# Will this change to a Trainium2 kernel pass its check?

The kernel runs 3 model parts in a row (beit, qwen317, starcoder3) on the 8 cores of one Trainium2 chip. It is written with Tile and Bass and kept as a source tree under src/, which a build step joins into one file. The check builds it, runs it in the instruction-level simulator with the race detector on, and compares the outputs with a reference. The source before the change passes.

## The change

~~~diff
--- a/src/beit/mlp.py
+++ b/src/beit/mlp.py
@@ -58,11 +58,12 @@
 def send(k, x, tiles, ends):
     for w in ends:
         k.nc.gpsimd.wait_ge(k.s.fw[w % 2], 2 * (w // 2) + 2)
-    exchange.scatter(k, x, tiles_of(k, "bgot", tiles), tiles_of(k, "bpart", tiles))
+    exchange.scatter(k, x, tiles_of(k, "bgot" if tiles[0] >= 3 else "blate", tiles), tiles_of(k, "bpart", tiles))
 def leave(k, at, x_in, tiles):
     t, n, o = k.t, at.n, own(k, tiles)
     for x in x_in:
         k.nc.tensor.wait_ge(k.s.got[x], 16)
-    sums = fold(k, n, [tiles_of(k, "bgot", (m,))[:, 0, :] for m in tiles], 8)
+    got = tiles_of(k, "bgot" if tiles[0] >= 3 else "blate", tiles)
+    sums = fold(k, n, [got[:, i, :] for i in range(len(tiles))], 8)
     return residual.add(k, at._replace(n=n + 1), n, sums, "ls_m", o.start, o.stop, t.by[:, o, :])
 
--- a/src/beit/plan.py
+++ b/src/beit/plan.py
@@ -11,14 +11,15 @@
     *stack(arena.BEIT_W, 0, 1, ("bqkv_w", [128, 3, 8, 128], BF), ("bo_w", [128, 1024], BF)),
     *stack(arena.BEIT_W + 8_192, 0, 4, ("bup_w", [128, 8, 512], BF), ("bdown_w", [128, 4, 1024], BF)),
     *stack(arena.ACTS, 0, 0, ("bx", [128, 5, 1024], BF), ("bh0", [128, 8, 640], BF), ("bxn", [128, 2, 1024], BF)),
-    *stack(arena.ACTS, 1, 5, ("bgot_r", [128, 3, 1024], BF)),
+    *stack(arena.ACTS, 1, 2, ("bgot_r", [128, 3, 1024], BF)),
+    *stack(6_144, 4, 7, ("blate", [128, 3, 1024], BF)),
     *stack(arena.ACTS + 6_144, 1, 2, ("bgot_l", [128, 2, 1024], BF)),
     *stack(arena.ACTS + 10_240, 1, 4, ("bhall_r", [128, 384, 8], BF)),
     *stack(arena.ACTS + 16_384, 1, 2, ("bhall_l", [128, 256, 8], BF)),
     *stack(arena.ACTS + 20_480, 1, 1, ("bpts", [128, 2, 640], BF), ("bmix", [128, 128], BF)),
     *stack(arena.ACTS + 24_576, 0, 4, ("bpart_r", [128, 3, 1024], BF)),
     *stack(arena.ACTS + 30_720, 0, 2, ("bpart_l", [128, 2, 1024], BF)),
-    *stack(arena.ACTS + 34_816, 0, 5, ("bxt", [128, 80, 8], F32)),
+    *stack(arena.ACTS + 34_816, 0, 7, ("bxt", [128, 80, 8], F32)),
     *stack(arena.ACTS + 37_376, 0, 4, ("bhs", [128, 80, 8], BF)),
     *stack(arena.ACTS + 38_656, 0, 1, ("bqkv", [128, 5, 384], BF), ("bqkt", [128, 3, 640], BF), ("bpos", [128, 2, 1152], BF), ("bp", [128, 2, 2, 640], BF)),
     *stack(arena.ACTS + 38_656, 2, 4, ("bhr", [128, 2, 512], BF), ("bhidt", [128, 2, 512], BF)),
@@ -51,6 +52,8 @@
     i = VECTORS.index(name)
     return (k.t.bvecf if f32 else k.t.bvec)[:, 8 * i:8 * i + 8]
 def tiles_of(k, name, tiles):
+    if name == "blate":
+        return k.t.blate[:]
     last = tiles[0] >= 3
     whole = getattr(k.t, f"{name}_{'l' if last else 'r'}")[:]
     size = whole.shape[1] // (2 if last else 3)
--- a/src/qwen317/plan.py
+++ b/src/qwen317/plan.py
@@ -15,7 +15,7 @@
            ("qp", [128, 4, 256], BF), ("qpts", [128, 2, 512], BF), ("qmix", [128, 2, 256], BF)),
     *stack(A + 62_720, 0, 3, ("qcg", [128, 2, 3, 128], F32), ("qsg", [128, 2, 3, 128], F32), ("qcs", [128, 2, 2, 64], BF), ("qg", [128, 2, 128], BF)),
     *stack(A + 62_720, 5, 9, ("qrows", [33, 3072], BF)),
-    *stack(6_400, 2, 3, ("qz", [128, 256, 8], BF)),
+    *stack(6_144, 2, 3, ("qz", [128, 256, 8], BF)),
     *stack(A + 42_752, 4, 5, ("qhall", [128, 256, 16], BF)),
     *stack(A + 50_944, 2, 5, ("qhs", [128, 32, 16], BF), ("qzs", [128, 32, 8], BF)),
     *stack(A + 52_480, 2, 6, ("qx", [128, 32, 16], F32)),
--- a/src/schedule.py
+++ b/src/schedule.py
@@ -25,8 +25,8 @@
             at = beit_front(k)
             at, turned = beit_handover(k, at)
             at, *before = qwen_attention(k, at, turned)
-            at, y0 = qwen_mlp(k, at, *before)
-            star_mlp(k, at, y0)
+            at = qwen_mlp(k, at, *before)
+            star_mlp(k, at)
             finish(k)
         with tc.If(nc.sync.partition_id() == 0):
             for i in range(2):
@@ -177,16 +177,13 @@
             if i == h == 0:
                 norm.table(k)
                 at = q_tok.enter_finish(k, at, 1, 14)
-                nc.gpsimd.wait_ge(s.got[14], 16)
-                b_mlp.send(k, 12, (0, 1, 2), [beit_down])
     at = q_mlp.down(k, at._replace(w=w + 2), 0, w + 1, 10)
     q_attn.send(k, 15, 0, (at.w - 2, at.w - 1))
-    at = b_mlp.leave(k, at, (12,), (0, 1, 2))
-    by_done, w = (s.nd, at.dve), at.w
+    nc.gpsimd.wait_ge(s.got[15], 16)
+    b_mlp.send(k, 12, (0, 1, 2), [beit_down])
+    w = at.w
     for h in range(2):
         q_mlp.block(k, w, w, 1, 0, h, 14)
-    at = rows(k, at, t.by[:], t.brows[:], by_done, (by_act, by_act))
-    y0 = (at.n - 2, at.n - 1)
     stream.issue(k, star.loads(k, 2, ((s.pw, 2 * w + 2),)))
     q_mlp.block(k, w + 1, w, 1, 1, 0, 14)
     norm.table(k)
@@ -202,12 +199,12 @@
     q_attn.send(k, 16, 1, (at.w - 2, at.w - 1))
     nc.gpsimd.wait_ge(s.pw, 2 * at.w)
     exchange.grant(k, 1)
-    return at, y0
+    return at
 def publish(k, x, y, out, ends):
     for n in ends:
         k.nc.gpsimd.wait_ge(k.s.fn[n % 4], n // 4 + 1)
     exchange.gather_rows(k, x, y[:, :].rearrange("(m r p) f -> m r p f", p=16, r=8), out)
-def star_mlp(k, at, y0):
+def star_mlp(k, at):
     nc, s, t = k.nc, k.s, k.t
     w = at.w
     for h in range(2):
@@ -228,7 +225,9 @@
     at = s_tok.arrive_finish(k, at, 1, 18)
     for i in (1, 2):
         at = s_mlp.down(k, at, 0, i, turned, 21 + i)
-    publish(k, 19, k.y[0], t.brows[:], y0)
+    at = b_mlp.leave(k, at, (12,), (0, 1, 2))
+    at = rows(k, at, t.by[:], t.brows[:], (s.nd, at.dve), (by_act, by_dve))
+    publish(k, 19, k.y[0], t.brows[:], (at.n - 2, at.n - 1))
     at = rows(k, at, t.qy[:], t.qrows[:32, :2048], y1_done, (by_act, by_dve))
     for n in (at.n - 4, at.n - 3):
         nc.scalar.wait_ge(s.fn[n % 4], n // 4 + 1)
--- a/src/starcoder3/plan.py
+++ b/src/starcoder3/plan.py
@@ -5,7 +5,7 @@
 A, Q = arena.ACTS, arena.QWEN_W
 ROWS = [
     *stack(14_848, 0, 9, ("srow", [1, 768], BF)),
-    *stack(6_144, 0, 9, ("pick", [33, 32], BF)),
+    *stack(17_664, 0, 9, ("pick", [33, 32], BF)),
     *stack(Q, 4, 7, ("sup0_w", [128, 16, 768], BF)),
     *stack(arena.BEIT_W + 12_288, 5, 7, ("sup1_w", [128, 8, 768], BF)),
     *stack(Q + 24_576, 6, 7, ("sdown_w", [128, 6, 3072], BF)),
~~~

## Review

The change moves bgot_r's MLP use to a new tile blate, delays the BEiT scatter and fold, and shifts qz and pick. This read of src/schedule.py is to show the order of engine calls around lines 1 to 80: where do the phases begin and which waits do they set?

~~~text
$ cat -n src/schedule.py | sed -n '1,80p'
1	from types import SimpleNamespace
2	from src.beit import attention as b_attn, mlp as b_mlp, plan as beit, qkv as b_qkv, residual as b_res
3	from src.common import arena, consts, exchange, norm, sems, stream, vectors
4	from src.common.evac import by_act, by_dve
5	from src.common.gains import merge, scale
6	from src.common.rows import rows
7	from src.common.stream import landed
8	from src.common.types import At, BF, F32
9	from src.common.warm import warm
10	from src.qwen317 import attention as q_attn, mlp as q_mlp, plan as qwen, qkv as q_qkv, tables, tokens as q_tok
11	from src.starcoder3 import mlp as s_mlp, plan as star, tokens as s_tok
12	def run(tc, ins, outs):
13	    nc = tc.nc
14	    base = -(-nc.sbuf_base // 32) * 32
15	    with nc.sbuf_tensor("arena", [128, arena.SBUF // 2], BF), nc.psum_tensor("psum", [128, 4096], F32) as psum:
16	        t = arena.place(nc, base, consts.ROWS + beit.ROWS + qwen.ROWS + star.ROWS)
17	        k = SimpleNamespace(tc=tc, nc=nc, ins=ins, outs=outs, s=sems.take(tc), t=t, psum=psum, load={}, dmas=0)
18	        k.y = [nc.dram_tensor(f"y{i}", list(outs[i].shape), BF) for i in range(2)]
19	        done = {(k.s.end, 4): [v[:] for n, v in vars(t).items() if n[:4] != "sout" and n not in star.UNDER_OUT] + [psum[:, :]]}
20	        done |= {(k.s.got[21], 16): [getattr(t, n)[:] for n in star.UNDER_OUT]}
21	        done |= {(k.s.got[19 + i], 16): [k.y[i][:, :]] for i in range(2)}
22	        done |= {(k.s.got[27 + i], 16): [getattr(t, f"sout{i}")[:]] for i in range(6)}
23	        with tc.tile_critical(name="layers", done=done):
24	            begin(k)
25	            at = beit_front(k)
26	            at, turned = beit_handover(k, at)
27	            at, *before = qwen_attention(k, at, turned)
28	            at, y0 = qwen_mlp(k, at, *before)
29	            star_mlp(k, at, y0)
30	            finish(k)
31	        with tc.If(nc.sync.partition_id() == 0):
32	            for i in range(2):
33	                nc.sync.dma_start(outs[i][:, :], k.y[i][:, :])
34	            for m in range(2):
35	                for i in range(3):
36	                    nc.sync.dma_start(outs[2][128 * m:128 * m + 128, 1024 * i:1024 * i + 1024], getattr(t, f"sout{3 * m + i}")[:])
37	def finish(k):
38	    nc, s = k.nc, k.s
39	    for x in range(33):
40	        if x not in (7, 9):
41	            nc.gpsimd.wait_ge(s.sent[x], 16)
42	    for c in range(2):
43	        nc.gpsimd.wait_ge(s.credit_sent[c], 16)
44	    for eng in (nc.tensor, nc.scalar, nc.vector, nc.gpsimd):
45	        eng.drain().then_inc(s.end, 1)
46	def begin(k):
47	    nc, s, t = k.nc, k.s, k.t
48	    stream.issue(k, beit.loads(k, 0))
49	    vectors.load(k, nc.scalar, s.vec, t.bvec, [f"beit_{n}" for n in beit.VECTORS[:2]])
50	    for i, n in enumerate("qkv"):
51	        nc.scalar.dma_start(t.bbias[:, i * 128:i * 128 + 128], k.ins[f"beit_b_{n}"][:].unsqueeze(0)).then_inc(s.vec, 16)
52	    norm.table(k)
53	    consts.build(k)
54	    nc.tensor.wait_ge(s.cp, 2)
55	    nc.tensor.wait_ge(s.cd, 6)
56	    warm(k, 0, 20)
57	    vectors.load(k, nc.gpsimd, s.vec2, t.bvec[:, 16:], [f"beit_{n}" for n in beit.VECTORS[2:]])
58	    nc.gpsimd.dma_start(t.brow[:], k.ins["beit_b_up"][:].unsqueeze(0)).then_inc(s.vec2, 16)
59	    vectors.load(k, nc.gpsimd, s.vec2, t.qvec, qwen.VECTORS)
60	    qwen.small(k, nc.gpsimd)
61	    nc.gpsimd.dma_start(t.srow[:], k.ins["starcoder3_b_up"][:].unsqueeze(0)).then_inc(s.vec2, 16)
62	    k.pid = nc.sync.partition_id()
63	    stream.issue(k, beit.loads(k, 1))
64	    stream.issue(k, qwen.loads(k, 0))
65	    stream.issue(k, beit.mlp_loads(k))
66	    stream.issue(k, qwen.loads(k, 1, (s.got[3], 16)))
67	    stream.issue(k, qwen.loads(k, 2, (s.got[8], 16)))
68	    stream.issue(k, qwen.loads(k, 3))
69	def beit_front(k):
70	    nc, s, t = k.nc, k.s, k.t
71	    at, turned = b_qkv.run(k, At())
72	    b_qkv.vectors(k)
73	    tables.vectors(k)
74	    at = b_res.start(k, at)
75	    nc.gpsimd.wait_ge(s.pn, at.n)
76	    exchange.grant(k, 0)
77	    nc.gpsimd.wait_ge(s.credit[0], 16)
78	    b_attn.ready(k, turned)
79	    return b_attn.run(k, at, (3, 4, 0, 1, 2), {3: (0, (3,)), 4: (1, (4,)), 2: (2, (0, 1, 2))}, {})
80	def beit_handover(k, at):
~~~

The lines show run() calling begin, beit_front, beit_handover, qwen_attention, qwen_mlp, star_mlp, finish inside one tile_critical. What do lines 80 to 159 of src/schedule.py do with exchanges before the MLP send?

~~~text
$ cat -n src/schedule.py | sed -n '80,159p'
80	def beit_handover(k, at):
81	    nc, s, t = k.nc, k.s, k.t
82	    last, rest, made, w, g = (3, 4), (0, 1, 2), [], t.qqkv_w, qwen.vec(k, "qwen317_g_a")
83	    for eng in (nc.scalar, nc.vector):
84	        eng.wait_ge(s.cd, 13)
85	        landed(k, eng, "qwq", "qwk", "qwv")
86	    scale(k, w, g, 8)
87	    at = b_mlp.enter_sum(k, at, (0, 1), last)
88	    warm(k, at.n, 2)
89	    at = b_mlp.enter_center(k, at, last)
90	    warm(k, at.n, 2)
91	    at, step = b_mlp.enter_finish(k, at, last)
92	    b_mlp.gather(k, 3, last, step)
93	    merge(k, w, 8, range(3))
94	    warm(k, at.n, 3)
95	    at = b_mlp.enter_sum(k, at, (2,), rest)
96	    warm(k, at.n, 3)
97	    nc.tensor.wait_ge(s.vec2, b_qkv.VEC2)
98	    at = b_mlp.enter_center(k, at, rest)
99	    warm(k, at.n, 2)
100	    made.append(at.n)
101	    at = b_mlp.up(k, at, 3, 3)
102	    at, step = b_mlp.enter_finish(k, at, rest)
103	    b_mlp.activate(k, 0, made[0])
104	    made.append(at.n)
105	    at = b_mlp.up(k, at, 4, 3)
106	    b_mlp.activate(k, 1, made[1])
107	    for i, m in enumerate(last):
108	        at = mlp_down(k, at, m, i, made[i], i)
109	        b_mlp.send(k, 5 + i, (m,), (at.w - 1,))
110	    b_mlp.gather(k, 4, rest, step)
111	    merge(k, w, 8, range(3, 8))
112	    tables.build(k)
113	    y = t.by[:, 48:, :]
114	    norm.table(k)
115	    warm(k, at.n, 4)
116	    at = b_mlp.leave(k, at, (5, 6), last)
117	    at = norm.rms_sum(k, at, y)
118	    warm(k, at.n, 4)
119	    at = q_tok.arrive(k, at, 8, y)
120	    for m in (0, 1):
121	        made.append(at.n)
122	        at = b_mlp.up(k, at, m, 4)
123	        b_mlp.activate(k, 2 + m, made[2 + m])
124	    at = mlp_down(k, at, 0, 2, made[2], 2)
125	    norm.table(k)
126	    n = at.n
127	    return b_mlp.turn(k, at, 3, made[3]), n
128	def mlp_down(k, at, m, i, made, sent):
129	    n = at.n
130	    at = b_mlp.turn(k, at, i, made)
131	    return b_mlp.down(k, at, m, i, n, sent)
132	def qwen_attention(k, at, turned):
133	    nc, s, t = k.nc, k.s, k.t
134	    u, before = at.soft, at.n - 1
135	    at = q_qkv.product(k, at, 0, 8)
136	    at = q_qkv.rotate(k, at, 0)
137	    at = b_mlp.down(k, at, 1, 3, turned, 2)
138	    warm(k, at.n, 4)
139	    for m in range(2):
140	        n = at.n
141	        if m == 1:
142	            at = q_qkv.product(k, at, 1, 8)
143	            at = q_qkv.rotate(k, at, 1)
144	            warm(k, at.n, 8)
145	            n = at.n
146	        at = q_qkv.turn(k, at, m)
147	        warm(k, at.n, 3)
148	        at = q_attn.score(k, at, m, n)
149	        warm(k, at.n, 6)
150	        at = q_attn.mix(k, at, m, u + 2 * m)
151	        warm(k, at.n, 2)
152	        n = at.n - 1
153	        if m == 1:
154	            at = q_tok.enter_sum(k, at, 0, 10)
155	        if m == 0:
156	            for eng in (nc.scalar, nc.vector):
157	                for x in (5, 6):
158	                    eng.wait_ge(s.sent[x], 16)
159	        at = q_attn.project(k, at, m, n, 10 + m)
~~~

The lines so far end inside qwen_attention. This read is to show the second half of src/schedule.py: in lines 160 to 239, where do exchange 12, leave, rows and publish stand before the change, and which waits surround them?

~~~text
$ cat -n src/schedule.py | sed -n '160,239p'
160	    done = (s.pw, 2 * at.w)
161	    at = q_tok.enter_finish(k, at, 0, 13)
162	    n = at.n
163	    at = b_mlp.up(k, at, 2, 4)
164	    b_mlp.activate(k, 4, n, before)
165	    at = mlp_down(k, at, 2, 4, n, 2)
166	    sent = at.w - 1
167	    return q_tok.enter_sum(k, at, 1, 11), done, sent
168	def qwen_mlp(k, at, attention_done, beit_down):
169	    nc, s, t = k.nc, k.s, k.t
170	    stream.issue(k, qwen.loads(k, 4, (s.got[13], 16)))
171	    stream.issue(k, star.loads(k, 0, (attention_done,)))
172	    stream.issue(k, star.loads(k, 1, ((s.got[15], 16),)))
173	    w = at.w
174	    for i in range(2):
175	        for h in range(2):
176	            q_mlp.block(k, w + i, w, 0, i, h, 13)
177	            if i == h == 0:
178	                norm.table(k)
179	                at = q_tok.enter_finish(k, at, 1, 14)
180	                nc.gpsimd.wait_ge(s.got[14], 16)
181	                b_mlp.send(k, 12, (0, 1, 2), [beit_down])
182	    at = q_mlp.down(k, at._replace(w=w + 2), 0, w + 1, 10)
183	    q_attn.send(k, 15, 0, (at.w - 2, at.w - 1))
184	    at = b_mlp.leave(k, at, (12,), (0, 1, 2))
185	    by_done, w = (s.nd, at.dve), at.w
186	    for h in range(2):
187	        q_mlp.block(k, w, w, 1, 0, h, 14)
188	    at = rows(k, at, t.by[:], t.brows[:], by_done, (by_act, by_act))
189	    y0 = (at.n - 2, at.n - 1)
190	    stream.issue(k, star.loads(k, 2, ((s.pw, 2 * w + 2),)))
191	    q_mlp.block(k, w + 1, w, 1, 1, 0, 14)
192	    norm.table(k)
193	    n = at.n
194	    at = s_tok.arrive_sum(k, q_tok.leave(k, at, 0, 15), 0, n)
195	    step = [at]
196	    def center():
197	        step[0] = s_tok.arrive_center(k, step[0], 0)
198	    q_mlp.block(k, w + 1, w, 1, 1, 1, 14, center)
199	    at = s_tok.arrive_finish(k, step[0]._replace(w=w + 2), 0, 17)
200	    stream.issue(k, star.loads(k, 3, ((s.pw, 2 * at.w), (s.got[17], 16))))
201	    at = q_mlp.down(k, at, 1, w + 1, 11)
202	    q_attn.send(k, 16, 1, (at.w - 2, at.w - 1))
203	    nc.gpsimd.wait_ge(s.pw, 2 * at.w)
204	    exchange.grant(k, 1)
205	    return at, y0
206	def publish(k, x, y, out, ends):
207	    for n in ends:
208	        k.nc.gpsimd.wait_ge(k.s.fn[n % 4], n // 4 + 1)
209	    exchange.gather_rows(k, x, y[:, :].rearrange("(m r p) f -> m r p f", p=16, r=8), out)
210	def star_mlp(k, at, y0):
211	    nc, s, t = k.nc, k.s, k.t
212	    w = at.w
213	    for h in range(2):
214	        s_mlp.block(k, w, 0, h, 17)
215	    turned = at.n
216	    at = s_mlp.turn(k, at._replace(w=w + 1), 0, w)
217	    norm.table(k)
218	    n = at.n
219	    at = s_tok.arrive_sum(k, q_tok.leave(k, at, 1, 16), 1, n)
220	    y1_done = (s.fn[n % 4], n // 4 + 1)
221	    for eng in (nc.scalar, nc.vector):
222	        for x in (15, 16):
223	            eng.wait_ge(s.sent[x], 16)
224	    nc.gpsimd.wait_ge(s.credit[1], 16)
225	    at = s_tok.arrive_center(k, at, 1)
226	    at = s_mlp.down(k, at, 0, 0, turned, 21)
227	    nc.gpsimd.wait_ge(s.sent[12], 16)
228	    at = s_tok.arrive_finish(k, at, 1, 18)
229	    for i in (1, 2):
230	        at = s_mlp.down(k, at, 0, i, turned, 21 + i)
231	    publish(k, 19, k.y[0], t.brows[:], y0)
232	    at = rows(k, at, t.qy[:], t.qrows[:32, :2048], y1_done, (by_act, by_dve))
233	    for n in (at.n - 4, at.n - 3):
234	        nc.scalar.wait_ge(s.fn[n % 4], n // 4 + 1)
235	    nc.scalar.copy(t.qrows[:32, 2048:], t.qrows[:32, :1024]).then_inc(s.res2, 1)
236	    publish(k, 20, k.y[1], t.qrows[:32, :2048], range(at.n - 4, at.n))
237	    w = at.w
238	    for h in range(2):
239	        s_mlp.block(k, w, 1, h, 18)
~~~

Lines 177 to 185 send 12 after got[14], then leave reads it before block 1; line 227 waits for sent[12]. The schedule lines did not show the bytes of the Starcoder tiles. This read of src/starcoder3/plan.py is to show each placement and load: which star tile lies on bpart_r or at the end of bxt?

~~~text
$ cat -n src/starcoder3/plan.py | sed -n '1,60p'
1	from src.common import arena
2	from src.common.arena import stack
3	from src.common.stream import by_features, by_rows
4	from src.common.types import BF, F32
5	A, Q = arena.ACTS, arena.QWEN_W
6	ROWS = [
7	    *stack(14_848, 0, 9, ("srow", [1, 768], BF)),
8	    *stack(6_144, 0, 9, ("pick", [33, 32], BF)),
9	    *stack(Q, 4, 7, ("sup0_w", [128, 16, 768], BF)),
10	    *stack(arena.BEIT_W + 12_288, 5, 7, ("sup1_w", [128, 8, 768], BF)),
11	    *stack(Q + 24_576, 6, 7, ("sdown_w", [128, 6, 3072], BF)),
12	    *stack(A + 10_240, 5, 6, ("shall0", [128, 128, 24], BF)),
13	    *stack(A + 24_576, 5, 7, ("shall1", [128, 128, 24], BF)),
14	    *stack(A + 37_376, 5, 7, ("sx", [128, 32, 24], F32), ("shs", [128, 32, 24], BF)),
15	    *stack(Q + 86_016, 6, 7, ("shr", [128, 2, 768], BF)),
16	    *stack(A, 7, 7, ("spart", [128, 2, 3072], BF), ("shidt", [128, 2, 768], BF)),
17	    *stack(A + 42_752, 7, 7, ("srows", [16, 6, 1024], BF)),
18	    *stack(Q + 73_728, 7, 7, ("sgot", [128, 2, 3072], BF)),
19	    *stack(arena.BEIT_W, 7, 7, *((f"sout{i}", [128, 1024], BF) for i in range(6))),
20	]
21	UNDER_OUT = ("qact", "qhr", "qhidt", "bqkv_w", "bo_w", "bup_w", "bdown_w", "sup1_w")
22	def loads(k, part, gates):
23	    up, t = k.ins["starcoder3_w_up"], k.t
24	    for gate in gates:
25	        k.nc.sync.wait_ge(*gate)
26	    if part == 0:
27	        yield "sup0", [d for h in range(2) for d in by_features(t.sup0_w[:, 8 * h:8 * h + 8, :], up, h)], None
28	    elif part == 1:
29	        yield "sup1", by_features(t.sup1_w, up, 2), None
30	        yield "sbias", [(t.qrows[32:33, :], k.ins["starcoder3_b_down"][:].unsqueeze(0))], None
31	    else:
32	        a, b = ((0, 4), (4, 6))[part - 2]
33	        yield f"sdown{part - 2}", by_rows(t.sdown_w[:, a:b], k.ins["starcoder3_w_down"][128 * a:128 * b, :], 1024), None
34	def up_weight(k, j, cols):
35	    return k.t.sup0_w[:, j, cols] if j < 16 else k.t.sup1_w[:, j - 16, cols]
~~~

bpart_r (ACTS+24,576, dies 4) lies exactly under shall1 (born 5), and qz (dies 3) under blate (born 4). Hazards named: H1 shall1 written by exchange 18 while a delayed 12 still reads bpart_r; H2 blate written over qz; H3 bxt lifetime to leave; H4 gpsimd order. How does src/common/exchange.py scatter, gather and grant?

~~~text
$ cat -n src/common/exchange.py | sed -n '1,70p'
1	def scatter(k, x, out, in_):
2	    return k.nc.gpsimd.remote_dma_broadcast_einops(
3	        out, in_, remote_sem=k.s.got[x], local_sem=k.s.sent[x], rearrange="R (S p) m f -> S (R p) m f", sizes={"p": 16})
4	def gather(k, x, out, in_):
5	    return k.nc.gpsimd.remote_dma_broadcast_einops(
6	        out, in_, remote_sem=k.s.got[x], local_sem=k.s.sent[x], repeat="R p m f -> S p m R f")
7	def gather_rows(k, x, out, in_):
8	    return k.nc.gpsimd.remote_dma_broadcast_einops(
9	        out, in_, remote_sem=k.s.got[x], local_sem=k.s.sent[x], repeat="R (m p) f -> S m R p f", sizes={"p": 16})
10	def gather_tokens(k, x, out, in_):
11	    return k.nc.gpsimd.remote_dma_broadcast_einops(
12	        out, in_, remote_sem=k.s.got[x], local_sem=k.s.sent[x], repeat="R p f -> S (R p) f")
13	def grant(k, c):
14	    return k.nc.gpsimd.remote_sem_update_broadcast(remote_sem=k.s.credit[c], local_sem=k.s.credit_sent[c])
~~~

The placement lines did not show who touches the star tokens. This read of src/starcoder3/tokens.py is to show arrive_sum, arrive_center and arrive_finish: which exchange gathers into shall0 and shall1, and which waits precede it?

~~~text
$ cat -n src/starcoder3/tokens.py | sed -n '1,60p'
1	from src.common import exchange, norm
2	from src.common.arena import wide
3	from src.common.evac import by_act, by_dve
4	from src.common.types import OP
5	from src.qwen317.plan import vec
6	from src.qwen317.tokens import spread
7	def arrive_sum(k, at, m, n):
8	    nc, s, t = k.nc, k.s, k.t
9	    own = slice(16 * m, 16 * m + 16)
10	    nc.gpsimd.wait_ge(s.fn[n % 4], n // 4 + 1)
11	    nc.gpsimd.tensor_copy(t.sx[:, own, 16:], t.qy[:, own, :8]).then_inc(s.res, 1)
12	    nc.vector.tensor_copy(t.sx[:, own, :16], t.qy[:, own, :]).then_inc(s.nd, 1)
13	    nc.vector.wait_ge(s.res, m + 1)
14	    return norm.ln_sum(k, at._replace(dve=at.dve + 1), t.sx[:, own, :])
15	def arrive_center(k, at, m):
16	    return norm.ln_center(k, at, k.t.sx[:, 16 * m:16 * m + 16, :], 3072)
17	def arrive_finish(k, at, m, x):
18	    nc, s, t = k.nc, k.s, k.t
19	    own = slice(16 * m, 16 * m + 16)
20	    at = norm.ln_finish(k, at, vec(k, "starcoder3_g_m"), vec(k, "starcoder3_b_m"), 3072, 1, t.shs[:, own, :])
21	    nc.gpsimd.wait_ge(s.nd, at.dve)
22	    exchange.gather(k, x, spread((t.shall0, t.shall1)[m][:]), t.shs[:, own, :].rearrange("p (m t) c -> p m (t c)", t=16))
23	    return at
24	def leave(k, at, m, i, x_in, x_out):
25	    nc, s, t, w = k.nc, k.s, k.t, at.w
26	    nc.tensor.wait_ge(s.fw[w % 2], 2 * (w // 2))
27	    for last in (False, True):
28	        if last:
29	            nc.tensor.wait_ge(s.got[x_in], 16)
30	        for h in range(2):
31	            bank = wide(k, w)[:16, 512 * h:512 * h + 512]
32	            cols = slice(1024 * i + 512 * h, 1024 * i + 512 * h + 512)
33	            if last:
34	                nc.tensor.matmul(bank, t.sel[:], t.sgot[:, m, cols], start=False, stop=True).then_inc(s.pw, 1)
35	            else:
36	                nc.tensor.matmul(bank, t.pick[:, 16 * m:16 * m + 16], t.qrows[:, cols], start=True, stop=False)
37	    for h in range(2):
38	        half = slice(512 * h, 512 * h + 512)
39	        (by_act if h else by_dve)(k, t.srows[:, 3 * m + i, half], wide(k, w)[:16, half], (s.pw, 2 * w + 1 + h), s.fw[w % 2])
40	    nc.gpsimd.wait_ge(s.fw[w % 2], 2 * (w // 2) + 2)
41	    exchange.gather_tokens(k, x_out, getattr(t, f"sout{3 * m + i}")[:], t.srows[:, 3 * m + i, :])
42	    return at._replace(w=w + 1)
~~~

The placement lines did not show the readers of blate or the writers of bpart_r. This read of src/beit/mlp.py is to show send, leave and down: how are the got tiles read, and which counters order it?

~~~text
$ cat -n src/beit/mlp.py | sed -n '1,75p'
1	from src.beit import residual
2	from src.beit.plan import tiles_of, vec
3	from src.common import exchange, norm
4	from src.common.arena import narrow, narrow16, wide
5	from src.common.evac import by_act, by_dve
6	from src.common.matmul import accumulate, flip, fold
7	from src.common.stream import landed
8	from src.common.types import AF
9	def own(k, tiles):
10	    return slice(16 * tiles[0], 16 * tiles[-1] + 16)
11	def enter_sum(k, at, x_in, tiles):
12	    nc, t, n, o = k.nc, k.t, at.n, own(k, tiles)
13	    for x in x_in:
14	        nc.tensor.wait_ge(k.s.got[x], 16)
15	    sums = fold(k, n, [tiles_of(k, "bgot", (m,))[:, 0, :] for m in tiles], 8)
16	    at = residual.add(k, at._replace(n=n + 1), n, sums, "ls_a", o.start, o.stop, t.bxt[:, o, :])
17	    return norm.ln_sum(k, at, t.bxt[:, o, :])
18	def enter_center(k, at, tiles):
19	    return norm.ln_center(k, at, k.t.bxt[:, own(k, tiles), :], 1024)
20	def enter_finish(k, at, tiles):
21	    o = own(k, tiles)
22	    at = norm.ln_finish(k, at, vec(k, "g_m"), vec(k, "b_m"), 1024, 0, k.t.bhs[:, o, :])
23	    return residual.add_bias(k, at, o.start, o.stop), at.dve
24	def gather(k, x, tiles, step):
25	    k.nc.gpsimd.wait_ge(k.s.nd, step)
26	    exchange.gather(k, x, tiles_of(k, "bhall", tiles).rearrange("p (m r t) c -> p m r (t c)", r=8, t=16),
27	                    k.t.bhs[:, own(k, tiles), :].rearrange("p (m t) c -> p m (t c)", t=16))
28	def up(k, at, m, x):
29	    nc, s, t, n = k.nc, k.s, k.t, at.n
30	    nc.tensor.wait_ge(s.got[x], 16)
31	    landed(k, nc.tensor, "bup_w")
32	    nc.tensor.wait_ge(s.fn[n % 4], n // 4)
33	    accumulate(k, narrow(k, n), lambda j: tiles_of(k, "bhall", (m,))[:, :, j], lambda j: t.bup_w[:, j, :], 8, t.brow[:]).then_inc(s.pn, 1)
34	    return at._replace(n=n + 1)
35	def activate(k, i, n, after=None):
36	    nc, s = k.nc, k.s
37	    if after is not None:
38	        nc.scalar.wait_ge(s.pn, after + 1)
39	    nc.scalar.wait_ge(s.pn, n + 1)
40	    nc.scalar.activation(k.t.bhr[:, i % 2, :], narrow(k, n), AF.Gelu_apprx_tanh).then_inc(s.fn[n % 4], 1)
41	def turn(k, at, i, made):
42	    n = at.n
43	    k.nc.tensor.wait_ge(k.s.fn[made % 4], made // 4 + 1)
44	    flip(k, n, k.t.bhr[:, i % 2, :], 4)
45	    by_dve(k, k.t.bhidt[:, i % 2, :], narrow16(k, n)[:, :512], (k.s.pn, n + 1), k.s.fn[n % 4])
46	    return at._replace(n=n + 1)
47	def down(k, at, m, i, turned, sent):
48	    nc, s, t, w = k.nc, k.s, k.t, at.w
49	    landed(k, nc.tensor, "bdown_w")
50	    nc.tensor.wait_ge(s.fn[turned % 4], turned // 4 + 1)
51	    nc.tensor.wait_ge(s.fw[w % 2], 2 * (w // 2))
52	    for h in range(2):
53	        cols = slice(h * 512, h * 512 + 512)
54	        accumulate(k, wide(k, w)[:, cols], lambda c: t.bhidt[:, i % 2, c * 128:c * 128 + 128], lambda c: t.bdown_w[:, c, cols], 4).then_inc(s.pw, 1)
55	        (nc.scalar if h else nc.vector).wait_ge(s.sent[sent], 16)
56	        (by_act if h else by_dve)(k, tiles_of(k, "bpart", (m,))[:, 0, cols], wide(k, w)[:, cols], (s.pw, 2 * w + 1 + h), s.fw[w % 2])
57	    return at._replace(w=w + 1)
58	def send(k, x, tiles, ends):
59	    for w in ends:
60	        k.nc.gpsimd.wait_ge(k.s.fw[w % 2], 2 * (w // 2) + 2)
61	    exchange.scatter(k, x, tiles_of(k, "bgot", tiles), tiles_of(k, "bpart", tiles))
62	def leave(k, at, x_in, tiles):
63	    t, n, o = k.t, at.n, own(k, tiles)
64	    for x in x_in:
65	        k.nc.tensor.wait_ge(k.s.got[x], 16)
66	    sums = fold(k, n, [tiles_of(k, "bgot", (m,))[:, 0, :] for m in tiles], 8)
67	    return residual.add(k, at._replace(n=n + 1), n, sums, "ls_m", o.start, o.stop, t.by[:, o, :])
~~~

The placement lines did not show who reads qz. This read of src/qwen317/tokens.py is to show arrive, enter_sum, enter_finish and leave: where qz and qhall are gathered and which exchanges, waits and tiles belong to these steps?

~~~text
$ cat -n src/qwen317/tokens.py | sed -n '1,75p'
1	from src.common import exchange, norm
2	from src.common.matmul import fold
3	from src.common.types import OP
4	from src.qwen317.plan import vec
5	def arrive(k, at, x, y):
6	    nc, s, t = k.nc, k.s, k.t
7	    at = norm.rms_finish(k, at, y, None, 1024, 0, t.qzs[:])
8	    nc.gpsimd.wait_ge(s.nd, at.dve)
9	    exchange.gather(k, x, spread(t.qz[:]), t.qzs[:].rearrange("p (m t) c -> p m (t c)", t=16))
10	    nc.vector.tensor_copy(t.qx[:].rearrange("p t (h j) -> p t h j", h=2), y.unsqueeze(2).to_broadcast([128, 32, 2, 8])).then_inc(s.nd, 1)
11	    return at._replace(dve=at.dve + 1)
12	def enter_sum(k, at, m, x):
13	    nc, s, t, n = k.nc, k.s, k.t, at.n
14	    own = slice(16 * m, 16 * m + 16)
15	    nc.tensor.wait_ge(s.got[x], 16)
16	    sums = fold(k, n, [t.qgot[:, m, :]], 16)
17	    nc.vector.wait_ge(s.nd, at.dve)
18	    nc.vector.wait_ge(s.pn, n + 1)
19	    nc.vector.tensor_tensor(t.qx[:, own, :], t.qx[:, own, :], sums, op=OP.add).then_inc(s.fn[n % 4], 1)
20	    nc.vector.wait_ge(s.fn[n % 4], n // 4 + 1)
21	    return norm.rms_sum(k, at._replace(n=n + 1), t.qx[:, own, :])
22	def enter_finish(k, at, m, x):
23	    nc, s, t = k.nc, k.s, k.t
24	    own = slice(16 * m, 16 * m + 16)
25	    at = norm.rms_finish(k, at, t.qx[:, own, :], vec(k, "qwen317_g_m"), 2048, 0, t.qhs[:, own, :])
26	    nc.gpsimd.wait_ge(s.nd, at.dve)
27	    exchange.gather(k, x, spread(t.qhall[:])[:, m:m + 1], t.qhs[:, own, :].rearrange("p (m t) c -> p m (t c)", t=16))
28	    return at
29	def leave(k, at, m, x_in):
30	    nc, s, t, n = k.nc, k.s, k.t, at.n
31	    own = slice(16 * m, 16 * m + 16)
32	    nc.tensor.wait_ge(s.got[x_in], 16)
33	    sums = fold(k, n, [t.qgot[:, m, :]], 16)
34	    nc.vector.wait_ge(s.pn, n + 1)
35	    nc.vector.tensor_tensor(t.qy[:, own, :], t.qx[:, own, :], sums, op=OP.add).then_inc(s.fn[n % 4], 1)
36	    nc.vector.wait_ge(s.fn[n % 4], n // 4 + 1)
37	    return at._replace(n=n + 1)
38	def spread(hall):
39	    return hall.rearrange("p (m r t) c -> p m r (t c)", r=8, t=16)
~~~

blate is read by fold on tensor, and arrive gathers exchange 8 into qz. exchange uses one broadcast operation with sent and got semaphores, and grant is a semaphore update broadcast beside the DMA. The reads did not show what the docs say of remote DMA ordering. This grep of docs is to show which pages speak of remote DMA and first-in order: which file and lines state whether a later remote transfer or semaphore update follows an earlier one?

~~~text
$ grep -rnE 'remote_dma|remote_sem|FIFO|in order|same queue' docs
(library or docs, not printed)
~~~

qz's reader lies in the product, not yet seen, and the reads did not list the users of the moved tiles. This grep over the whole of src is to show each line that names qz, bxt, by, brows, bpart, bgot, shall1 or pick: which readers and writers exist for the hazards of shared bytes?

~~~text
$ grep -rnE 't\.qz\b|t\.bxt|t\.by\b|brows|bpart|bgot|shall1|t\.pick|\.qpart|qrows|sent\[|credit' src
src/starcoder3/tokens.py:22:    exchange.gather(k, x, spread((t.shall0, t.shall1)[m][:]), t.shs[:, own, :].rearrange("p (m t) c -> p m (t c)", t=16))
src/starcoder3/tokens.py:36:                nc.tensor.matmul(bank, t.pick[:, 16 * m:16 * m + 16], t.qrows[:, cols], start=True, stop=False)
src/starcoder3/mlp.py:15:    accumulate(k, bank, lambda j: (t.shall0, t.shall1)[m][:, :, j], lambda j: up_weight(k, j, cols), 24, t.srow[:, cols]).then_inc(s.pw, 1)
src/starcoder3/plan.py:13:    *stack(A + 24_576, 5, 7, ("shall1", [128, 128, 24], BF)),
src/starcoder3/plan.py:30:        yield "sbias", [(t.qrows[32:33, :], k.ins["starcoder3_b_down"][:].unsqueeze(0))], None
src/qwen317/tokens.py:9:    exchange.gather(k, x, spread(t.qz[:]), t.qzs[:].rearrange("p (m t) c -> p m (t c)", t=16))
src/qwen317/mlp.py:33:    nc.scalar.wait_ge(s.sent[sent], 16)
src/qwen317/mlp.py:34:    nc.vector.wait_ge(s.sent[sent], 16)
src/qwen317/plan.py:17:    *stack(A + 62_720, 5, 9, ("qrows", [33, 3072], BF)),
src/qwen317/plan.py:51:    return (k.t.qpart0, k.t.qpart1)[m]
src/qwen317/qkv.py:10:    accumulate(k, wide(k, w)[:, :512], lambda j: t.qz[:, m * 128:m * 128 + 128, j], lambda j: t.qqkv_w[:, j, :], 8).then_inc(s.pw, 2)
src/schedule.py:41:            nc.gpsimd.wait_ge(s.sent[x], 16)
src/schedule.py:43:        nc.gpsimd.wait_ge(s.credit_sent[c], 16)
src/schedule.py:77:    nc.gpsimd.wait_ge(s.credit[0], 16)
src/schedule.py:113:    y = t.by[:, 48:, :]
src/schedule.py:158:                    eng.wait_ge(s.sent[x], 16)
src/schedule.py:188:    at = rows(k, at, t.by[:], t.brows[:], by_done, (by_act, by_act))
src/schedule.py:223:            eng.wait_ge(s.sent[x], 16)
src/schedule.py:224:    nc.gpsimd.wait_ge(s.credit[1], 16)
src/schedule.py:227:    nc.gpsimd.wait_ge(s.sent[12], 16)
src/schedule.py:231:    publish(k, 19, k.y[0], t.brows[:], y0)
src/schedule.py:232:    at = rows(k, at, t.qy[:], t.qrows[:32, :2048], y1_done, (by_act, by_dve))
src/schedule.py:235:    nc.scalar.copy(t.qrows[:32, 2048:], t.qrows[:32, :1024]).then_inc(s.res2, 1)
src/schedule.py:236:    publish(k, 20, k.y[1], t.qrows[:32, :2048], range(at.n - 4, at.n))
src/common/consts.py:21:    nc.vector.memset(t.pick[32:33, :], 1.0)
src/common/consts.py:29:        nc.vector.tensor_copy(t.pick[:32, :], t.ident[:32, :32])
src/common/exchange.py:3:        out, in_, remote_sem=k.s.got[x], local_sem=k.s.sent[x], rearrange="R (S p) m f -> S (R p) m f", sizes={"p": 16})
src/common/exchange.py:6:        out, in_, remote_sem=k.s.got[x], local_sem=k.s.sent[x], repeat="R p m f -> S p m R f")
src/common/exchange.py:9:        out, in_, remote_sem=k.s.got[x], local_sem=k.s.sent[x], repeat="R (m p) f -> S m R p f", sizes={"p": 16})
src/common/exchange.py:12:        out, in_, remote_sem=k.s.got[x], local_sem=k.s.sent[x], repeat="R p f -> S (R p) f")
src/common/exchange.py:14:    return k.nc.gpsimd.remote_sem_update_broadcast(remote_sem=k.s.credit[c], local_sem=k.s.credit_sent[c])
src/common/sems.py:21:        credit=many("credit", 6), credit_sent=many("credit_sent", 6),
src/beit/mlp.py:15:    sums = fold(k, n, [tiles_of(k, "bgot", (m,))[:, 0, :] for m in tiles], 8)
src/beit/mlp.py:16:    at = residual.add(k, at._replace(n=n + 1), n, sums, "ls_a", o.start, o.stop, t.bxt[:, o, :])
src/beit/mlp.py:17:    return norm.ln_sum(k, at, t.bxt[:, o, :])
src/beit/mlp.py:19:    return norm.ln_center(k, at, k.t.bxt[:, own(k, tiles), :], 1024)
src/beit/mlp.py:55:        (nc.scalar if h else nc.vector).wait_ge(s.sent[sent], 16)
src/beit/mlp.py:56:        (by_act if h else by_dve)(k, tiles_of(k, "bpart", (m,))[:, 0, cols], wide(k, w)[:, cols], (s.pw, 2 * w + 1 + h), s.fw[w % 2])
src/beit/mlp.py:61:    exchange.scatter(k, x, tiles_of(k, "bgot", tiles), tiles_of(k, "bpart", tiles))
src/beit/mlp.py:66:    sums = fold(k, n, [tiles_of(k, "bgot", (m,))[:, 0, :] for m in tiles], 8)
(51 lines in all)
~~~

Reads closed H3: bxt ends at ACTS+37,376 (34,816+2,560), where sx begins. The earlier listing over src was cut at 40 of 51 lines. This grep over the whole of src is to show the complete list of lines naming sent, credit, got or grant: who waits for the end of exchange 12 before exchange 18?

~~~text
$ grep -rnE 'sent\[|credit|grant|s\.got\[' src
src/starcoder3/tokens.py:29:            nc.tensor.wait_ge(s.got[x_in], 16)
src/starcoder3/mlp.py:12:        nc.tensor.wait_ge(s.got[x], 16)
src/qwen317/tokens.py:15:    nc.tensor.wait_ge(s.got[x], 16)
src/qwen317/tokens.py:32:    nc.tensor.wait_ge(s.got[x_in], 16)
src/qwen317/mlp.py:11:        nc.tensor.wait_ge(s.got[x], 16)
src/qwen317/mlp.py:33:    nc.scalar.wait_ge(s.sent[sent], 16)
src/qwen317/mlp.py:34:    nc.vector.wait_ge(s.sent[sent], 16)
src/qwen317/qkv.py:7:    nc.tensor.wait_ge(s.got[x], 16)
src/schedule.py:20:        done |= {(k.s.got[21], 16): [getattr(t, n)[:] for n in star.UNDER_OUT]}
src/schedule.py:21:        done |= {(k.s.got[19 + i], 16): [k.y[i][:, :]] for i in range(2)}
src/schedule.py:22:        done |= {(k.s.got[27 + i], 16): [getattr(t, f"sout{i}")[:]] for i in range(6)}
src/schedule.py:41:            nc.gpsimd.wait_ge(s.sent[x], 16)
src/schedule.py:43:        nc.gpsimd.wait_ge(s.credit_sent[c], 16)
src/schedule.py:66:    stream.issue(k, qwen.loads(k, 1, (s.got[3], 16)))
src/schedule.py:67:    stream.issue(k, qwen.loads(k, 2, (s.got[8], 16)))
src/schedule.py:76:    exchange.grant(k, 0)
src/schedule.py:77:    nc.gpsimd.wait_ge(s.credit[0], 16)
src/schedule.py:158:                    eng.wait_ge(s.sent[x], 16)
src/schedule.py:170:    stream.issue(k, qwen.loads(k, 4, (s.got[13], 16)))
src/schedule.py:172:    stream.issue(k, star.loads(k, 1, ((s.got[15], 16),)))
src/schedule.py:180:                nc.gpsimd.wait_ge(s.got[14], 16)
src/schedule.py:200:    stream.issue(k, star.loads(k, 3, ((s.pw, 2 * at.w), (s.got[17], 16))))
src/schedule.py:204:    exchange.grant(k, 1)
src/schedule.py:223:            eng.wait_ge(s.sent[x], 16)
src/schedule.py:224:    nc.gpsimd.wait_ge(s.credit[1], 16)
src/schedule.py:227:    nc.gpsimd.wait_ge(s.sent[12], 16)
src/common/exchange.py:3:        out, in_, remote_sem=k.s.got[x], local_sem=k.s.sent[x], rearrange="R (S p) m f -> S (R p) m f", sizes={"p": 16})
src/common/exchange.py:6:        out, in_, remote_sem=k.s.got[x], local_sem=k.s.sent[x], repeat="R p m f -> S p m R f")
src/common/exchange.py:9:        out, in_, remote_sem=k.s.got[x], local_sem=k.s.sent[x], repeat="R (m p) f -> S m R p f", sizes={"p": 16})
src/common/exchange.py:12:        out, in_, remote_sem=k.s.got[x], local_sem=k.s.sent[x], repeat="R p f -> S (R p) f")
src/common/exchange.py:13:def grant(k, c):
src/common/exchange.py:14:    return k.nc.gpsimd.remote_sem_update_broadcast(remote_sem=k.s.credit[c], local_sem=k.s.credit_sent[c])
src/common/sems.py:21:        credit=many("credit", 6), credit_sent=many("credit_sent", 6),
src/beit/mlp.py:14:        nc.tensor.wait_ge(k.s.got[x], 16)
src/beit/mlp.py:30:    nc.tensor.wait_ge(s.got[x], 16)
src/beit/mlp.py:55:        (nc.scalar if h else nc.vector).wait_ge(s.sent[sent], 16)
src/beit/mlp.py:65:        k.nc.tensor.wait_ge(k.s.got[x], 16)
~~~

The list over src is complete: line 227 is the wait on sent[12] before 18, and it is each core's own; the grant at line 204 stands right behind a wait on pw. The docs grep pointed to docs/trainium-docs/engines/05-dma-engines.md lines 303 and 425. This read around 425 asks: in which cases may the completion of a later transfer stand for the reads of an earlier one?

~~~text
$ cat -n docs/trainium-docs/engines/05-dma-engines.md | sed -n '420,434p'
(library or docs, not printed)
~~~

The verdict asks: does the missing cross-core order between the reads of 12 and the writes of 18 fire as a race?

## Verdict

1. The change sends 12 after got[15], lands it in blate, and moves leave and rows behind exchange 18.
2. Placement: blate fills 6,144 to 12,288 from phase 4; qz dies at 3. The PE reads qz in product before down; 15 waits for fw, and 12 waits for got[15], so peers' writes follow. bxt ends at ACTS+37,376 (34,816+2,560), where sx starts. The placement is closed.
3. Order: gpsimd issues 15 before it waits for got[15]; leave waits for got[12]. No cycle was seen.
4. Heaviest risk: bpart_r and shall1 both lie at ACTS+24,576, 6,144 bytes. 12 reads bpart_r on core C; 18 from core P writes C's shall1. Before, each core's tensor queue waited for got[12] in leave before sending 16, and line 32 of src/qwen317/tokens.py waits for got[16] before 18, so C's 12 had arrived everywhere.
5. Now got[12] is awaited after 18. Line 227 waits for P's own sent[12], not C's; grant(1) at line 204 stands right behind a wait on pw, and no wait on sent[12] stands ahead of it. got[16] and got[17] show that C issued 12, not that its reads for other cores ended.
6. The docs say nothing orders transfers across the 16 engines, so a data race is likely.

Forecast: data race.

## The check

~~~text
tile_stack_beit_qwen317_starcoder3.py: 33 modules, 1318 lines
E   concourse.bass_interp.WorkerRaceCondition: Worker process crashed during simulation: 1 (exit code 1), 2 (exit code 1), 3 (exit code 1), 4 (exit code 1), 5 (exit code 1), 6 (exit code 1), 7 (exit code 1), 8 (exit code 1)
E   Worker 1 raised bass_rust.RaceCondition: Multi-core race on timed_kernel/shall1_185: prior op issued by core 0, current op issued by core 7 (detected on core 0)
E   WRITE(timed_kernel/shall1_185) without proper synchronization with prior op READ(timed_kernel/bpart_r_128) that updates sent12 to 16, but this WRITE only waited on sent12 >= 0. The prior op reads the source of core 0's remote-DMA group 14: 8 of 8 directions arrived; core 0 semaphore 152: arrival value 14, this WRITE is ordered after 0; core 2 semaphore 152: arrival value 14, this WRITE is ordered after 0; core 7 semaphore 152: arrival value 14, this WRITE is ordered after 0; core 4 semaphore 152: arrival value 14, this WRITE is ordered after 0; core 1 semaphore 152: arrival value 14, this WRITE is ordered after 0; core 6 semaphore 152: arrival value 14, this WRITE is ordered after 0; core 5 semaphore 152: arrival value 14, this WRITE is ordered after 0; core 3 semaphore 152: arrival value 14, this WRITE is ordered after 0 (semaphore values counted in increments since the start of the program).
E   Prior Instruction I-2193 :  PL RemoteDMABroadcastHostgenTriggerAnt wait:S[fw0]>=26 out=[dt.bfloat16@timed_kernel/blate_122_set:[[3072, 128], [1, 3072]]] in=[dt.bfloat16@timed_kernel/bpart_r_128_set:[[3072, 128], [1, 3072]]] contiguous_bytes=6144 remote_sem=152 remote_sem_name=got12 local_sem_update=SyncUpdate(sync_type='semaphore', id=196, ant_name='sent12', update_mode='sem-add-imm', update_value=16, update_reg=None) src_stride_d=4194304 src_stride_i=262144 src_stride_j=0 dst_stride_s=4194304 dst_stride_i=262144 dst_stride_j=0 dim_i=16 dim_j=1 dst_shared=False cce=0 cce_dtype=0 replica_group_size=8 port_peer_only=False  layer=timed_kernel
E   Current Instruction I-2630 :  PL RemoteDMABroadcastHostgenTriggerAnt wait:S[nd]>=43 out=[dt.bfloat16@timed_kernel/shall1_185_set:[[3072, 128], [1, 3072]]] in=[dt.bfloat16@timed_kernel/shs_187_set+384:[[768, 128], [1, 384]]] contiguous_bytes=768 remote_sem=158 remote_sem_name=got18 local_sem_update=SyncUpdate(sync_type='semaphore', id=202, ant_name='sent18', update_mode='sem-add-imm', update_value=16, update_reg=None) src_stride_d=0 src_stride_i=262144 src_stride_j=0 dst_stride_s=768 dst_stride_i=262144 dst_stride_j=0 dim_i=128 dim_j=1 dst_shared=False cce=0 cce_dtype=0 replica_group_size=8 port_peer_only=False  layer=timed_kernel
E   Prior READ AP: PhysicalAccessPattern(ap=[[3072, 16], [1, 3072]], offset=0, dtype=dt.bfloat16, dynamic_ap_info=None, memref='timed_kernel/bpart_r_128', memsetref='timed_kernel/bpart_r_128_set', shape_register=None, bass_ap=None)
E   Current WRITE AP: PhysicalAccessPattern(ap=[[3072, 128], [1, 384]], offset=2688, dtype=dt.bfloat16, dynamic_ap_info=None, memref='timed_kernel/shall1_185', memsetref='timed_kernel/shall1_185_set', shape_register=None, bass_ap=None)
E   Shadow view of prior READ:505
E   Shadow view of current WRITE:1548
E   Prior Instruction Traceback:
E     File "test_sim_stack_beit_qwen317_starcoder3.py", line 1161, in test_tile_stack_beit_qwen317_starcoder3
E       _rtest()
E     File "test_sim_stack_beit_qwen317_starcoder3.py", line 867, in test_tile_stack_beit_qwen317_starcoder3
E       _ret = tile_stack_beit_qwen317_starcoder3_kernel(tc, ins, outs)
E     File "src/main.py:14, in tile_stack_beit_qwen317_starcoder3_kernel
E       schedule__run(tc, ins, outs)
E     File "src/schedule.py:28, in schedule__run
E       at = schedule__qwen_mlp(k, at, *before)
E     File "src/schedule.py:183, in schedule__qwen_mlp
E       beit_mlp__send(k, 12, (0, 1, 2), [beit_down])
E     File "src/beit/mlp.py:61, in beit_mlp__send
E       common_exchange__scatter(k, x, beit_plan__tiles_of(k, "bgot" if tiles[0] >= 3 else "blate", tiles), beit_plan__tiles_of(k, "bpart", tiles))
E     File "src/common/exchange.py:2, in common_exchange__scatter
E       return k.nc.gpsimd.remote_dma_broadcast_einops(
E     File "concourse/bass.py", line 830, in remote_dma_broadcast_einops
E   Current Instruction Traceback:
E     File "test_sim_stack_beit_qwen317_starcoder3.py", line 1161, in test_tile_stack_beit_qwen317_starcoder3
E       _rtest()
E     File "test_sim_stack_beit_qwen317_starcoder3.py", line 867, in test_tile_stack_beit_qwen317_starcoder3
E       _ret = tile_stack_beit_qwen317_starcoder3_kernel(tc, ins, outs)
E     File "src/main.py:14, in tile_stack_beit_qwen317_starcoder3_kernel
E       schedule__run(tc, ins, outs)
E     File "src/schedule.py:29, in schedule__run
E       schedule__star_mlp(k, at)
E     File "src/schedule.py:225, in schedule__star_mlp
E       at = starcoder3_tokens__arrive_finish(k, at, 1, 18)
E     File "src/starcoder3/tokens.py:22, in starcoder3_tokens__arrive_finish
E       common_exchange__gather(k, x, qwen317_tokens__spread((t.shall0, t.shall1)[m][:]), t.shs[:, own, :].rearrange("p (m t) c -> p m (t c)", t=16))
E     File "src/common/exchange.py:5, in common_exchange__gather
E       return k.nc.gpsimd.remote_dma_broadcast_einops(
E     File "concourse/bass.py", line 830, in remote_dma_broadcast_einops
E   (The other workers' errors are in this exception's `raised`, and on stderr.)
1 failed
~~~

## Finding the cause

The output answered yes: core 7's write of shall1 by exchange 18 is not ordered after core 0's read of bpart_r by 12, as the write is ordered only after value 0 of sent12. This grep of check.log asks: do all workers name this pair of tiles, or is a second pair named too?

~~~text
$ grep -rnE 'race on |without proper synchronization|SemaphoreRace|PsumBank' check.log
31:bass_rust.RaceCondition: Multi-core race on timed_kernel/shall1_185: prior op issued by core 7, current op issued by core 6 (detected on core 7)
97:bass_rust.RaceCondition: Multi-core race on timed_kernel/shall1_185: prior op issued by core 1, current op issued by core 7 (detected on core 1)
163:bass_rust.RaceCondition: Multi-core race on timed_kernel/shall1_185: prior op issued by core 3, current op issued by core 7 (detected on core 3)
229:bass_rust.RaceCondition: Multi-core race on timed_kernel/shall1_185: prior op issued by core 6, current op issued by core 7 (detected on core 6)
295:bass_rust.RaceCondition: Multi-core race on timed_kernel/shall1_185: prior op issued by core 2, current op issued by core 7 (detected on core 2)
361:bass_rust.RaceCondition: Multi-core race on timed_kernel/shall1_185: prior op issued by core 4, current op issued by core 7 (detected on core 4)
427:bass_rust.RaceCondition: Multi-core race on timed_kernel/shall1_185: prior op issued by core 0, current op issued by core 7 (detected on core 0)
493:bass_rust.RaceCondition: Multi-core race on timed_kernel/shall1_185: prior op issued by core 5, current op issued by core 7 (detected on core 5)
558:E   Worker 1 raised bass_rust.RaceCondition: Multi-core race on timed_kernel/shall1_185: prior op issued by core 0, current op issued by core 7 (detected on core 0)
559:E   WRITE(timed_kernel/shall1_185) without proper synchronization with prior op READ(timed_kernel/bpart_r_128) that updates sent12 to 16, but this WRITE only waited on sent12 >= 0. The prior op reads the source of core 0's remote-DMA group 14: 8 of 8 directions arrived; core 0 semaphore 152: arrival value 14, this
~~~

The verdict output named lines 183, 28 and 225 of the changed schedule. This read of src/schedule.py is to show the changed lines 178 to 232: where do grant(1), the wait on credit[1] and the wait on sent[12] now stand relative to 12 and 18?

~~~text
$ cat -n src/schedule.py | sed -n '178,232p'
178	                norm.table(k)
179	                at = q_tok.enter_finish(k, at, 1, 14)
180	    at = q_mlp.down(k, at._replace(w=w + 2), 0, w + 1, 10)
181	    q_attn.send(k, 15, 0, (at.w - 2, at.w - 1))
182	    nc.gpsimd.wait_ge(s.got[15], 16)
183	    b_mlp.send(k, 12, (0, 1, 2), [beit_down])
184	    w = at.w
185	    for h in range(2):
186	        q_mlp.block(k, w, w, 1, 0, h, 14)
187	    stream.issue(k, star.loads(k, 2, ((s.pw, 2 * w + 2),)))
188	    q_mlp.block(k, w + 1, w, 1, 1, 0, 14)
189	    norm.table(k)
190	    n = at.n
191	    at = s_tok.arrive_sum(k, q_tok.leave(k, at, 0, 15), 0, n)
192	    step = [at]
193	    def center():
194	        step[0] = s_tok.arrive_center(k, step[0], 0)
195	    q_mlp.block(k, w + 1, w, 1, 1, 1, 14, center)
196	    at = s_tok.arrive_finish(k, step[0]._replace(w=w + 2), 0, 17)
197	    stream.issue(k, star.loads(k, 3, ((s.pw, 2 * at.w), (s.got[17], 16))))
198	    at = q_mlp.down(k, at, 1, w + 1, 11)
199	    q_attn.send(k, 16, 1, (at.w - 2, at.w - 1))
200	    nc.gpsimd.wait_ge(s.pw, 2 * at.w)
201	    exchange.grant(k, 1)
202	    return at
203	def publish(k, x, y, out, ends):
204	    for n in ends:
205	        k.nc.gpsimd.wait_ge(k.s.fn[n % 4], n // 4 + 1)
206	    exchange.gather_rows(k, x, y[:, :].rearrange("(m r p) f -> m r p f", p=16, r=8), out)
207	def star_mlp(k, at):
208	    nc, s, t = k.nc, k.s, k.t
209	    w = at.w
210	    for h in range(2):
211	        s_mlp.block(k, w, 0, h, 17)
212	    turned = at.n
213	    at = s_mlp.turn(k, at._replace(w=w + 1), 0, w)
214	    norm.table(k)
215	    n = at.n
216	    at = s_tok.arrive_sum(k, q_tok.leave(k, at, 1, 16), 1, n)
217	    y1_done = (s.fn[n % 4], n // 4 + 1)
218	    for eng in (nc.scalar, nc.vector):
219	        for x in (15, 16):
220	            eng.wait_ge(s.sent[x], 16)
221	    nc.gpsimd.wait_ge(s.credit[1], 16)
222	    at = s_tok.arrive_center(k, at, 1)
223	    at = s_mlp.down(k, at, 0, 0, turned, 21)
224	    nc.gpsimd.wait_ge(s.sent[12], 16)
225	    at = s_tok.arrive_finish(k, at, 1, 18)
226	    for i in (1, 2):
227	        at = s_mlp.down(k, at, 0, i, turned, 21 + i)
228	    at = b_mlp.leave(k, at, (12,), (0, 1, 2))
229	    at = rows(k, at, t.by[:], t.brows[:], (s.nd, at.dve), (by_act, by_dve))
230	    publish(k, 19, k.y[0], t.brows[:], (at.n - 2, at.n - 1))
231	    at = rows(k, at, t.qy[:], t.qrows[:32, :2048], y1_done, (by_act, by_dve))
232	    for n in (at.n - 4, at.n - 3):
~~~

The eight workers' lines (31 to 493) all name shall1; line 559, for worker 1, adds the read of bpart_r under sent12. No second pair is printed. The source shows grant at line 201 and sent[12] at line 224. The question for the run: does a wait on sent[12] ahead of grant(1) order the two on all cores?

The message names core 7's exchange 18 writing shall1 on core 0 while core 0's exchange 12 may still read bpart_r, the same bytes at ACTS+24,576. Before, leave waited for got[12] on each core before that core sent 16, and each core took got[16] before 18, so all reads of 12 were ordered first. The change moved leave to line 228, behind 18 at line 225. Line 224 is a wait on the writer's own sent[12], and the grant of credit[1] at line 201 has a wait on pw right ahead of it but none on sent[12]; so the write is ordered after value 0 of the owner's sent12. Waiting for sent[12] ahead of grant(1) makes each owner's credit certify that its bpart_r is free, and line 221 already makes 18 wait for the credits.

~~~diff
--- a/src/schedule.py
+++ b/src/schedule.py
@@ -198,6 +198,7 @@
     at = q_mlp.down(k, at, 1, w + 1, 11)
     q_attn.send(k, 16, 1, (at.w - 2, at.w - 1))
     nc.gpsimd.wait_ge(s.pw, 2 * at.w)
+    nc.gpsimd.wait_ge(s.sent[12], 16)
     exchange.grant(k, 1)
     return at
 def publish(k, x, y, out, ends):
@@ -221,7 +222,6 @@
     nc.gpsimd.wait_ge(s.credit[1], 16)
     at = s_tok.arrive_center(k, at, 1)
     at = s_mlp.down(k, at, 0, 0, turned, 21)
-    nc.gpsimd.wait_ge(s.sent[12], 16)
     at = s_tok.arrive_finish(k, at, 1, 18)
     for i in (1, 2):
         at = s_mlp.down(k, at, 0, i, turned, 21 + i)
~~~

The check likely passes: the gpsimd queue takes sent[12] before it grants credit 1, each core's 18 follows all credits, and the late leave and blate stay as the change put them. A further race hidden behind the first one is the remaining risk, and nothing in the lines read points to one.

~~~text
tile_stack_beit_qwen317_starcoder3.py: 33 modules, 1318 lines
Relative error of output 0 in the simulator: 3.371e-03
Relative error of output 1 in the simulator: 4.970e-03
Relative error of output 2 in the simulator: 5.536e-03
1 passed
~~~

The fix was run again with one part left out at a time (lines of the changed kernel):
- src/schedule.py:201: needed; without it: E   concourse.bass_interp.WorkerRaceCondition: Worker process crashed during simulation: 1 (exit code 1), 2 (exit code 1), 3 (exit code 1), 4 (exit code 1), 5 (exit code 1), 6 (exit code 1), 7 (exit c
- src/schedule.py:224: not needed, the check passes without it.

What is left of the fix, which passes:

~~~diff
--- a/src/schedule.py
+++ b/src/schedule.py
@@ -198,6 +198,7 @@
     at = q_mlp.down(k, at, 1, w + 1, 11)
     q_attn.send(k, 16, 1, (at.w - 2, at.w - 1))
     nc.gpsimd.wait_ge(s.pw, 2 * at.w)
+    nc.gpsimd.wait_ge(s.sent[12], 16)
     exchange.grant(k, 1)
     return at
 def publish(k, x, y, out, ends):
~~~

## Why

Tiles bpart_r (src/beit/plan.py) and shall1 (src/starcoder3/plan.py) share the bytes at ACTS+24,576. In src/schedule.py the change moves b_mlp.leave, with its wait on got[12], behind exchange 18. The check then reports a RaceCondition: core 7's write of shall1 by 18 against core 0's read of bpart_r by exchange 12. Line 224 waits on the writer's own sent[12]. With a sent[12] wait added ahead of exchange.grant(k, 1), whose credit[1] gpsimd awaits before 18, the check passes; with that wait left out a WorkerRaceCondition comes back, its tiles not printed. No run isolates which wait had ordered the pair before; likely got[12] in leave, ahead of 16.

In these runs, 18 raced when leave stood behind it and no sent[12] wait preceded the grant, and held with leave ahead of 16 or with that wait ahead of each core's grant.

Read before the verdict: src/schedule.py:1-80, src/schedule.py:80-159, src/schedule.py:160-239, src/starcoder3/plan.py:1-60, src/common/exchange.py:1-70, src/starcoder3/tokens.py:1-60, src/beit/mlp.py:1-75, src/qwen317/tokens.py:1-75, docs/trainium-docs/engines/05-dma-engines.md:420-434.
